# Will this change to a Trainium2 kernel pass its check?

The kernel runs 3 model parts in a row (pe, gru, lumina) on the 8 cores of one Trainium2 chip. It is written with Tile and Bass and kept as a source tree under src/, which a build step joins into one file. The check builds it, runs it in the instruction-level simulator with the race detector on, and compares the outputs with a reference. The source before the change passes.

## The change

~~~diff
--- a/src/common/results.py
+++ b/src/common/results.py
@@ -1,5 +1,5 @@
 from src.common.names import BF, CORES
-RUN = 2048
+RUN = 4096
 class Rows:
     def __init__(self, k, name, rows, width):
         self.name, self.pieces = name, []
--- a/src/schedule.py
+++ b/src/schedule.py
@@ -20,7 +20,7 @@
         angles = lumina.Angles(k)
         g, late, early = gru.run(k, entry, [lambda: None, lambda: lumina.prefetch_late(k)])
         x = enter.norm_and_send(k, g, late)
-    with passage(k, "project", plan.PROJECT_USE, (y0,), (y1,)):
+    with passage(k, "project", plan.PROJECT_USE, (), (y0, y1)):
         ones = enter.blank(k)
         wide, narrow = mlp.rows(k, y)
         k.pe.after(k.dve, narrow)
@@ -31,16 +31,17 @@
         turns, v = lumina.project_heads(k, angles.mark, ones)
         y1.send(k, 64, 32, sb.g_y1[0:32, 1], (k.act, late[1]))
         y1.send(k, 0, 64, sb.g_y1[0:64, 0], (k.act, early()[1]))
-        y0.arrived(k, k.sp)
-    y0.store(k, k.outs[0], 10, 0)
-    with passage(k, "heads", plan.HEADS_USE, (y1,)):
+    with passage(k, "heads", plan.HEADS_USE):
         lumina.weigh_heads(k, turns, v)
-        y1.arrived(k, k.sp)
-    y1.store(k, k.outs[1], 6, 0)
-    with passage(k, "middle", plan.MIDDLE_USE):
+    with passage(k, "middle", plan.MIDDLE_USE, (y0, y1)):
         x2 = lumina.middle(k, x)
+        for out in (y0, y1):
+            out.arrived(k, k.sp)
+        k.x.arrived(k.sp, "h2b")
         warm(k, banks.of("warm_wo2"), 12)
         tables.use(k, tables.SILU)
+    y0.store(k, k.outs[0], 10, 0)
+    y1.store(k, k.outs[1], 6, 0)
     with passage(k, "tail", plan.TAIL_USE, (y2,)):
         mlp_of_lumina.run(k, x2, lambda cols, ready: y2.send(k, 0, 32, sb.l_yn[:, cols], ready, cols=cols))
         k.x.departed(k.pool, k.x.sent)
~~~

## Review

The diff moves the arrived calls of y0 and y1 into the "middle" passage and their store calls behind it, adds a wait for h2b on SP, changes the tuples given to the passages and raises RUN to 4096. This look opens the file of the second hunk, src/schedule.py, around all its hunks. In which order do the passages, sends, arrivals and stores stand before the change?

~~~text
$ cat -n src/schedule.py | sed -n '1,60p'
1	from concourse import mybir
2	from src.common import banks, tables
3	from src.common.results import Rows
4	from src.common.sections import passage, trunk
5	from src.common.warm import warm
6	from src.gru import layer as gru
7	from src.lumina import enter, plan
8	from src.lumina import layer as lumina
9	from src.lumina import mlp as mlp_of_lumina
10	from src.pe import layer as pe
11	from src.pe import mlp
12	def run(k):
13	    with k.tc.manual_schedule(engines={mybir.EngineType.SP}):
14	        stages(k)
15	def stages(k):
16	    sb = k.sb
17	    y0, y1, y2 = Rows(k, "y0", 160, 1024), Rows(k, "y1", 96, 768), Rows(k, "y2", 32, 1536)
18	    with trunk(k, "trunk"):
19	        y, entry = pe.run(k)
20	        angles = lumina.Angles(k)
21	        g, late, early = gru.run(k, entry, [lambda: None, lambda: lumina.prefetch_late(k)])
22	        x = enter.norm_and_send(k, g, late)
23	    with passage(k, "project", plan.PROJECT_USE, (y0,), (y1,)):
24	        ones = enter.blank(k)
25	        wide, narrow = mlp.rows(k, y)
26	        k.pe.after(k.dve, narrow)
27	        angles.make(k)
28	        k.x.arrived(k.pool, enter.NALL[1])
29	        y0.send(k, 0, 128, sb.pe_y0n[:, 0], (k.act, wide))
30	        y0.send(k, 128, 32, sb.pe_y0n[0:32, 1], (k.dve, narrow))
31	        turns, v = lumina.project_heads(k, angles.mark, ones)
32	        y1.send(k, 64, 32, sb.g_y1[0:32, 1], (k.act, late[1]))
33	        y1.send(k, 0, 64, sb.g_y1[0:64, 0], (k.act, early()[1]))
34	        y0.arrived(k, k.sp)
35	    y0.store(k, k.outs[0], 10, 0)
36	    with passage(k, "heads", plan.HEADS_USE, (y1,)):
37	        lumina.weigh_heads(k, turns, v)
38	        y1.arrived(k, k.sp)
39	    y1.store(k, k.outs[1], 6, 0)
40	    with passage(k, "middle", plan.MIDDLE_USE):
41	        x2 = lumina.middle(k, x)
42	        warm(k, banks.of("warm_wo2"), 12)
43	        tables.use(k, tables.SILU)
44	    with passage(k, "tail", plan.TAIL_USE, (y2,)):
45	        mlp_of_lumina.run(k, x2, lambda cols, ready: y2.send(k, 0, 32, sb.l_yn[:, cols], ready, cols=cols))
46	        k.x.departed(k.pool, k.x.sent)
47	        y2.arrived(k, k.sp)
48	    y2.store(k, k.outs[2], 2, 0)
~~~

The stages run trunk, project, heads, middle, tail, and line 39 stores y1 before the middle passage begins at line 40. Rows is imported from src.common.results, where the diff raises RUN. What do Rows, send, arrived and store do with RUN and with semaphores?

~~~text
$ cat -n src/common/results.py | sed -n '1,60p'
1	from src.common.names import BF, CORES
2	RUN = 2048
3	class Rows:
4	    def __init__(self, k, name, rows, width):
5	        self.name, self.pieces = name, []
6	        self.buf = k.nc.dram_tensor(f"rows_{name}", [CORES, rows, width], BF)
7	        self.got = k.tc.alloc_semaphore(f"got_{name}")
8	    def send(self, k, at, n, src, *ready, cols=slice(None)):
9	        key = f"{self.name}_{at}_{cols.start or 0}"
10	        for line, mark in ready:
11	            k.pool.after(line, mark)
12	        k.x.send(key, self.buf[:, at : at + n, cols], src, repeat="R p f -> S R p f")
13	        self.pieces.append(key)
14	    def arrived(self, k, line):
15	        for key in self.pieces:
16	            k.x.arrived(line, key)
17	        line.e.clobber_nop([line.e.lower_ap(self.buf[:, :, :])])
18	        line.e.nop().then_inc(self.got, 1)
19	    def store(self, k, out, blocks, first):
20	        n = CORES * 16
21	        dst = out[first * n : (first + blocks) * n, :].rearrange("(i c b) d -> i c (b d)", c=CORES, b=16)
22	        src = self.buf[:, 16 * first : 16 * (first + blocks), :].rearrange("c (i b) d -> i c (b d)", b=16)
23	        for i in range(blocks):
24	            k.nc.sync.dma_start(out=dst[i], in_=src[i], cond=k.pid < 1, max_dma_last_dim=RUN)
~~~

The src/schedule.py lines showed passage taking a use list and up to two tuples of Rows, and the diff changes those tuples; the import at line 4 points to src/common/sections.py. What do the fourth and fifth arguments of passage do, and when does a passage end?

~~~text
$ cat -n src/common/sections.py | sed -n '1,60p'
1	from contextlib import contextmanager
2	def trunk(k, name):
3	    return k.tc.tile_critical(name=name)
4	@contextmanager
5	def passage(k, name, uses, rows=(), sends=()):
6	    fin = k.tc.alloc_semaphore(f"fin_{name}")
7	    lines = (k.pe, k.act, k.dve, k.pool)
8	    done = {(fin, len(lines)): [*k.sb.whole(uses), *(r.buf[:, :, :] for r in sends)]}
9	    done |= {(r.got, 1): [r.buf[:, :, :]] for r in rows}
10	    with k.tc.tile_critical(name=name, done=done):
11	        yield
12	        for line in lines:
13	            line.after(line, line.n)
14	            line.e.nop().then_inc(fin, 1)
~~~

In src/common/sections.py lines 8-9, sends puts a buffer under the passage's fin semaphore at 4, and rows puts it under got at 1; lines 12-14 end a passage with four engine nops, SP not among them. src/common/results.py lines 15-16 leave the waits for the pieces to k.x. Where are k.x, its send, arrived and departed defined?

~~~text
$ cat -n src/common/exchange.py | sed -n '1,60p'
1	class Exchange:
2	    def __init__(self, tc, nc):
3	        self.tc, self.nc = tc, nc
4	        self.left, self.sent = tc.alloc_semaphore("exchange_left"), 0
5	        self.came = {}
6	    def send(self, key, dst, src, behind=None, **pattern):
7	        if behind:
8	            self.arrived(*behind)
9	        sem = self.tc.alloc_semaphore(f"came_{key}")
10	        self.nc.gpsimd.remote_dma_broadcast_einops(dst, src, sem, self.left, **pattern)
11	        self.sent += self.nc.gpsimd.remote_dma_broadcast_local_sem_inc
12	        self.came[key] = (sem, 16)
13	        return self.sent
14	    def gather(self, key, dst, src, behind=None):
15	        return self.send(key, dst, src, behind, repeat="R p f -> S p R f")
16	    def scatter(self, key, dst, src, behind=None):
17	        return self.send(key, dst, src, behind, rearrange="R p S f -> S p R f")
18	    def arrived(self, line, key):
19	        sem, value = self.came[key]
20	        if line.seen.get(key, 0) < value:
21	            line.e.wait_ge(sem, value)
22	            line.seen[key] = value
23	    def departed(self, line, sent):
24	        if line.seen.get("left", 0) < sent:
25	            line.e.wait_ge(self.left, sent)
26	            line.seen["left"] = sent
~~~

src/common/exchange.py lines 9-22 show that arrived waits for 16 on a semaphore made per key, which must already stand in came. The diff adds a wait for key "h2b" on SP. Where over src/ are keys like h2 sent and waited, and where are arrived, departed, done= and other users of SP or the sync queue?

~~~text
$ grep -rnE 'h2|\.arrived\(|departed\(|done=|k\.sp\b|\.sync\b|USE\b' src
src/main.py:17:        self.pool, self.sp = Line(tc, nc.gpsimd, "pool"), Line(tc, nc.sync, "sp")
src/pe/output.py:27:        k.x.arrived(k.pe, f"mix{j}")
src/pe/output.py:47:        sb.k_eps[:, 0:1], BANKS_NORM, sb.pe_h2[:, :, :], lambda i: vectors.col(k, "pe_g_m", i), lambda i: vectors.col(k, "pe_b_m", i), idle,
src/pe/layer.py:28:    loads.x[TILES - 1].done(k.sp)
src/pe/layer.py:36:    k.sp.after(k.dve, projected.turns[2, 0].done)
src/pe/layer.py:42:    k.x.arrived(k.sp, "mix2")
src/pe/layer.py:55:    h2 = output.run(k, x_mark, s, idle)
src/pe/layer.py:57:    act, x2_mark = mlp.up(k, h2, (mod.BANK, mod.send(k, k.mod, h2)))
src/pe/layer.py:60:        k.x.departed(line, k.x.sent)
src/pe/mlp.py:19:            inst = nc.tensor.matmul(ps, lhsT=sb.w_up[:, j // 4, c, (j % 4) * P : (j % 4 + 1) * P], rhs=sb.pe_h2[:, c], start=(c == 0), stop=(c == KC - 1))
src/pe/plan.py:40:    ("pe_h2", A0 + 15360, (P, 8, 160), BF, "wo", "up"),
src/pe/load.py:6:        batches[t].load(k.nc.sync, k.sb.pe_x[:, t], k.ins["pe_x"][t * 128 : (t + 1) * 128, :])
src/pe/load.py:9:        batch.load(k.nc.sync, k.sb.pe_angn[:, i], k.ins[name][:, :].rearrange("(t p) d -> p t d", p=128))
src/pe/load.py:14:    batch.load(nc.sync, sb.pe_xo[:, 0], mine[0:1, 0:8].squeeze(0))
src/pe/load.py:15:    batch.load(nc.sync, sb.pe_xo[0:32, 1], mine[0:1, 8:10].squeeze(0))
src/schedule.py:23:    with passage(k, "project", plan.PROJECT_USE, (y0,), (y1,)):
src/schedule.py:28:        k.x.arrived(k.pool, enter.NALL[1])
src/schedule.py:34:        y0.arrived(k, k.sp)
src/schedule.py:36:    with passage(k, "heads", plan.HEADS_USE, (y1,)):
src/schedule.py:38:        y1.arrived(k, k.sp)
src/schedule.py:40:    with passage(k, "middle", plan.MIDDLE_USE):
src/schedule.py:44:    with passage(k, "tail", plan.TAIL_USE, (y2,)):
src/schedule.py:46:        k.x.departed(k.pool, k.x.sent)
src/schedule.py:47:        y2.arrived(k, k.sp)
src/common/sections.py:10:    with k.tc.tile_critical(name=name, done=done):
src/common/results.py:16:            k.x.arrived(line, key)
src/common/results.py:24:            k.nc.sync.dma_start(out=dst[i], in_=src[i], cond=k.pid < 1, max_dma_last_dim=RUN)
src/common/vectors.py:42:    ins, engine = k.ins, k.nc.sync
src/common/exchange.py:8:            self.arrived(*behind)
src/common/exchange.py:23:    def departed(self, line, sent):
src/lumina/reduce.py:9:    k.x.departed(line, k.send_free)
src/lumina/reduce.py:21:    k.x.arrived(k.pe, f"{key}{half}")
src/lumina/output.py:37:        k.x.gather(f"h2{'ab'[half]}", sb.l_h2all[:, :, chunks].rearrange("p r c t -> p r (c t)"), sb.l_h2[:, chunks].rearrange("p c t -> p (c t)"), (k.pool, "att1"))
src/lumina/output.py:40:        sb.k_eps[:, 1:2], BANKS_NORM, sb.l_h2[:, :, :], sb.l_g2[:, :], mod.vector(k, SHIFT_M, 0, KC), lambda i: warm(k, BANK_SPARE, (4, 8)[i]), gather,
src/lumina/layer.py:6:    k.sp.after(k.pe, k.pe.n)
src/lumina/mlp.py:15:            k.x.arrived(k.pe, ("h2a", "h2b")[c // 6])
src/lumina/mlp.py:16:            inst = nc.tensor.matmul(gate, lhsT=sb.l_w_gate[:, c, j * P : (j + 1) * P], rhs=sb.l_h2all[:, :, c], start=(c == 0), stop=(c == KC - 1))
src/lumina/mlp.py:22:            inst = nc.tensor.matmul(up, lhsT=sb.l_w_up[:, c, j * P : (j + 1) * P], rhs=sb.l_h2all[:, :, c], start=(c == 0), stop=(c == KC - 1))
src/lumina/mlp.py:42:            reduce.send(k, "ff", spreads, "h2b")
src/lumina/plan.py:32:    ("l_h2all", V0 + 6144, (P, 8, 12, 32), BF, "l_in", "l_ff"),
(48 lines in all)
~~~

The grep shows src/lumina/output.py line 37 sending h2a and h2b with a wait on Pool for att1, src/lumina/mlp.py line 15 waiting for both on PE, and src/lumina/layer.py line 6 placing an SP wait on PE. When is half 1 of that gather issued within middle, and on what does it wait?

~~~text
$ cat -n src/lumina/output.py | sed -n '1,60p'
1	from src.common import banks, norm
2	from src.common.names import P
3	from src.common.warm import warm
4	from src.lumina import mod, reduce
5	from src.lumina.config import GATE_A, KC, OWN, SHIFT_M, TOKENS, WIDTH, XC
6	BANKS, BANKS_SUM, BANKS_NORM, BANK_SPARE = (banks.of(n) for n in ("part", "sum", "l_norm", "warm_wo2"))
7	def partials(k, mixed):
8	    nc, sb = k.nc, k.sb
9	    spreads = []
10	    for h in range(3):
11	        k.pe.after(k.dve, mixed[h])
12	    for i in range(2):
13	        k.stream.wait(k.pe, f"l_w_o{i}")
14	    for m in range(KC):
15	        ps = sb.bank(BANKS[m % 4])[:, 0:TOKENS]
16	        cols = slice(m * P, (m + 1) * P)
17	        if m >= 4:
18	            k.pe.after(*spreads[m - 4])
19	        nc.tensor.matmul(ps, lhsT=sb.l_w_o[:, 0, cols], rhs=sb.l_mix[:, 0], start=True, stop=False)
20	        mark = k.pe.mark(nc.tensor.matmul(ps, lhsT=sb.l_w_o[0:64, 1, cols], rhs=sb.l_mix[0:64, 1], start=False, stop=True))
21	        spreads.append(reduce.spread(k, m, ps, mark))
22	        if m % reduce.HALF == reduce.HALF - 1:
23	            reduce.send(k, "att", spreads, "nallb")
24	def finish(k, x_mark):
25	    nc, sb = k.nc, k.sb
26	    warm(k, BANK_SPARE, 5)
27	    k.dve.after(k.act, x_mark)
28	    for half in range(2):
29	        chunks = slice(reduce.HALF * half, reduce.HALF * (half + 1))
30	        x2 = sb.l_x2[:, chunks]
31	        reduce.gated(k, "att", half, BANKS_SUM[half], GATE_A, x2)
32	        k.dve.mark(nc.vector.tensor_add(sb.l_x2b[:, chunks], x2, sb.l_xT[:, :, :]))
33	        x2_mark = k.dve.mark(nc.vector.tensor_add(x2, x2, sb.l_xT[:, :, :]))
34	    def gather(half, mark):
35	        chunks = slice(6 * half, 6 * half + 6)
36	        k.pool.after(k.dve, mark)
37	        k.x.gather(f"h2{'ab'[half]}", sb.l_h2all[:, :, chunks].rearrange("p r c t -> p r (c t)"), sb.l_h2[:, chunks].rearrange("p c t -> p (c t)"), (k.pool, "att1"))
38	    norm.short_norm(
39	        k, x2_mark, sb.l_x2[:, :, :], sb.l_x2b[:, :, :], sb.l_c[:, :, :], sb.l_sq2[:, :, :], sb.l_rstd[:, 1], sb.l_rstd[:, 0], KC, OWN, WIDTH,
40	        sb.k_eps[:, 1:2], BANKS_NORM, sb.l_h2[:, :, :], sb.l_g2[:, :], mod.vector(k, SHIFT_M, 0, KC), lambda i: warm(k, BANK_SPARE, (4, 8)[i]), gather,
41	    )
42	    return x2_mark
~~~

The grep of src/ pointed also to src/lumina/layer.py, where line 6 waits on SP for PE. What do middle and prefetch_late put on SP and the sync queue?

~~~text
$ cat -n src/lumina/layer.py | sed -n '1,60p'
1	from src.lumina import attention, enter, load, mod, output, project
2	def prefetch_early(k):
3	    for key, out, in_ in load.projection_weights(k):
4	        k.stream.push(key, out, in_, [(k.pe, k.up_done[7])])
5	def prefetch_late(k):
6	    k.sp.after(k.pe, k.pe.n)
7	    for key, out, in_ in load.mlp_weights(k):
8	        k.stream.push(key, out, in_, [(k.pe, k.down_done)])
9	class Angles:
10	    def __init__(self, k):
11	        self.batch, self.mark = enter.load_angles(k), None
12	    def make(self, k):
13	        self.mark = enter.tables(k, self.batch)
14	def project_heads(k, angles, ones):
15	    return project.run(k, enter.spread(k, mod.gains(k)), angles, ones)
16	def weigh_heads(k, turns, v):
17	    output.partials(k, attention.run(k, turns, v))
18	def middle(k, x):
19	    return output.finish(k, x)
~~~

src/lumina/layer.py and output.py show no SP instruction in middle itself; h2b is sent on Pool after att1 and a DVE mark. The hazards are RUN 4096 breaking a DMA limit; y0 and y1 readers losing got; project's done mapping; a semaphore count; SP blocked at h2b. Where in the libraries do max_dma_last_dim and the done argument stand?

~~~text
$ grep -rnE 'max_dma_last_dim|def tile_critical|done_map|done: |done\.items|def clobber_nop|critical.*done|DMA_MAX|max_desc' lib/concourse
(library or docs, not printed)
~~~

The grep in lib/concourse pointed to tile_rust.pyi lines 849-854 for tile_critical with done, to bass_primitives_rust.pyi line 410 and bass_core_rust.pyi line 749 for max_dma_last_dim, and to sdma_sim.py line 81 for the descriptor maximum. What must done cover, and which semaphore does a later reader of y0 or y1 wait on?

~~~text
$ cat -n lib/concourse/tile_rust.pyi | sed -n '846,925p'
(library or docs, not printed)
~~~

tile_rust.pyi lines 849-855 only give the signature; they did not show what done must cover or what a later reader waits on. What do the docs say of tile_critical with done?

~~~text
$ grep -rnE 'done=|`done`|done map|max_dma_last_dim|wait_critical_data_deps|clobber_nop|MAX_BD|descriptor.{0,60}(65536|64 ?K|limit|at most)' docs
(library or docs, not printed)
~~~

The grep pointed to docs/trainium-docs/programming-models/02-tile.md lines 118-180, which divide the ordering under done= between Tile and the kernel and count values from a section's entry. Does a body in which y0 and y1 are clobbered in one section after being sent in another, with fin listed, keep its order?

~~~text
$ cat -n docs/trainium-docs/programming-models/02-tile.md | sed -n '135,185p'
(library or docs, not printed)
~~~

02-tile.md line 153 answers: under done=, a body instruction is held until what came before on its tensors is done, and later code that hangs on how the body used a listed tile waits for that tile's value. By line 160 the drains stay, with a warning, when a tensor written by the context or placed by alloc_sbuf_tensor_at is missing from done=, or when the body has a sem_clear or dma_reset. Moving y0 to sends and both clobbers to middle fits that. Which lines issue DMA, push the stream, set send_free or define the USE lists?

~~~text
$ grep -rnE 'stream\.push|dma_start|nc\.sync|k\.sp\b|send_free|_USE =|class Stream|gather\(\w+,|EngineType' src
src/main.py:17:        self.pool, self.sp = Line(tc, nc.gpsimd, "pool"), Line(tc, nc.sync, "sp")
src/main.py:19:        self.up_done, self.send_free = {}, 0
src/pe/layer.py:28:    loads.x[TILES - 1].done(k.sp)
src/pe/layer.py:30:        k.stream.push(key, out, in_)
src/pe/layer.py:36:    k.sp.after(k.dve, projected.turns[2, 0].done)
src/pe/layer.py:39:        k.stream.push(key, out, in_)
src/pe/layer.py:42:    k.x.arrived(k.sp, "mix2")
src/pe/layer.py:44:        k.stream.push(key, out, in_, [free])
src/pe/layer.py:46:    k.stream.push(*mod_loads[3], [(k.dve, x_mark)])
src/pe/load.py:6:        batches[t].load(k.nc.sync, k.sb.pe_x[:, t], k.ins["pe_x"][t * 128 : (t + 1) * 128, :])
src/pe/load.py:9:        batch.load(k.nc.sync, k.sb.pe_angn[:, i], k.ins[name][:, :].rearrange("(t p) d -> p t d", p=128))
src/pe/load.py:14:    batch.load(nc.sync, sb.pe_xo[:, 0], mine[0:1, 0:8].squeeze(0))
src/pe/load.py:15:    batch.load(nc.sync, sb.pe_xo[0:32, 1], mine[0:1, 8:10].squeeze(0))
src/gru/layer.py:9:            k.stream.push(key, out, in_, [(k.pe, mark)])
src/schedule.py:13:    with k.tc.manual_schedule(engines={mybir.EngineType.SP}):
src/schedule.py:34:        y0.arrived(k, k.sp)
src/schedule.py:38:        y1.arrived(k, k.sp)
src/schedule.py:47:        y2.arrived(k, k.sp)
src/common/lines.py:23:        engine.dma_start(out=out, in_=in_).then_inc(self.sem, 16)
src/common/stream.py:2:class Stream:
src/common/stream.py:14:        self.sp.e.dma_start(out=out, in_=in_).then_inc(self.sems[lane], 16)
src/common/results.py:24:            k.nc.sync.dma_start(out=dst[i], in_=src[i], cond=k.pid < 1, max_dma_last_dim=RUN)
src/common/vectors.py:42:    ins, engine = k.ins, k.nc.sync
src/common/exchange.py:14:    def gather(self, key, dst, src, behind=None):
src/lumina/reduce.py:9:    k.x.departed(line, k.send_free)
src/lumina/output.py:34:    def gather(half, mark):
src/lumina/layer.py:4:        k.stream.push(key, out, in_, [(k.pe, k.up_done[7])])
src/lumina/layer.py:6:    k.sp.after(k.pe, k.pe.n)
src/lumina/layer.py:8:        k.stream.push(key, out, in_, [(k.pe, k.down_done)])
src/lumina/mlp.py:29:    k.send_free = k.x.sent
src/lumina/plan.py:61:PROJECT_USE = (
src/lumina/plan.py:65:HEADS_USE = ("k_mats", "k_minus", "l_qa", "l_ka", "l_va", "l_m2", "l_PT", "l_lnr", "l_rl", "l_mix", "l_w_o", "l_send", "l_recv")
src/lumina/plan.py:66:MIDDLE_USE = ("k_mats", "k_eps", "l_mod", "l_g2", "l_recv", "l_x2", "l_xT", "l_x2b", "l_c", "l_sq2", "l_rstd", "l_h2", "l_h2all")
src/lumina/plan.py:67:TAIL_USE = (
~~~

The grep answers that stream pushes stand in src/pe/layer.py, src/gru/layer.py and src/lumina/layer.py, and that src/lumina/mlp.py line 29 sets send_free. HEADS_USE and MIDDLE_USE are printed; PROJECT_USE and TAIL_USE only by their first lines. The descriptor limit was not opened, and the overwriters of the send sources stay unread. Does the changed kernel pass the check?

## Verdict

1. The change moves the SP waits, clobbers and got increments of y0 and y1 into middle, adds an SP wait for h2b, issues both stores afterwards and doubles RUN.
2. Stores reading early: before, each store waited for got, which followed the came waits (results.py 15-18). The middle passage now lists both buffers under got at 1, incremented once each; the project passage lists both under fin at 4 (sections.py 8-14). By 02-tile.md lines 153-161 the clobbers wait for fin and the stores for got. Closed.
3. SP blocked at h2b, the weightiest risk: output.py 34-37 sends h2b from Pool after a DVE mark and att1. In schedule.py the SP work after the trunk is arrivals and stores; the pushes found lie in the layers' code and the late prefetch is called in the trunk. Nothing read in middle needs later SP work, so no cycle appears. Closed on those lines.
4. Semaphores: exchange.py 18-22 waits for 16 on one semaphore per key; a second waiter changes no count. Closed.
5. Send sources: got orders the row buffers, not SBUF, so no guard seen is lost; the overwriters were not read. Open, likely harmless.
6. RUN: store rows hold 16 times 1024, 768 or 1536 elements. The code behind the limit was not read; likely harmless.

Forecast: passes.

## The check

~~~text
tile_stack_pe_gru_lumina.py: 46 modules, 1838 lines
Relative error of output 0 in the simulator: 2.944e-03
Relative error of output 1 in the simulator: 3.911e-03
Relative error of output 2 in the simulator: 4.373e-03
1 passed
~~~

## What the pass rests on

The check passed, with relative errors of 2.944e-03, 3.911e-03 and 4.373e-03, which answers the question but does not show why. The moved stores rest on the came waits of results.py lines 15-16 in the middle passage. This try empties the piece lists of y0 and y1 just before those calls, while clobber, got and the h2b wait stay. Does the check still pass without the came waits?

The SP waits on the came semaphores of y0 and y1 order the remote writes from all cores into rows_y0 and rows_y1 before the clobber, and thereby before the stores that follow got. With the piece lists emptied, got still rises to 1 and Tile still waits for fin of the project passage, but fin counts engine nops and no arrivals. The h2b wait stays on SP, yet it is another semaphore. The store reads, or the clobber, should then be unordered with remote writes.

~~~diff
--- a/src/schedule.py
+++ b/src/schedule.py
@@ -36,6 +36,7 @@
     with passage(k, "middle", plan.MIDDLE_USE, (y0, y1)):
         x2 = lumina.middle(k, x)
         for out in (y0, y1):
+            out.pieces.clear()
             out.arrived(k, k.sp)
         k.x.arrived(k.sp, "h2b")
         warm(k, banks.of("warm_wo2"), 12)
~~~

The build should succeed and the race detector likely reports a RaceCondition on rows_y0 or rows_y1 between a remote write and the SP clobber or store, since the h2b wait likely does not order those writes.

~~~text
tile_stack_pe_gru_lumina.py: 46 modules, 1839 lines
E   concourse.bass_interp.WorkerRaceCondition: Worker process crashed during simulation: 1 (exit code 1)
E   Worker 1 raised bass_rust.RaceCondition: Multi-core race on rows_y0: prior op issued by core 0, current op issued by core 0 (detected on core 0)
E   READ(rows_y0) without proper synchronization with prior op WRITE(rows_y0) that updates came_y0_0_0 to 2, but this READ only waited on came_y0_0_0 >= 0. The current op is SDMA packets on HWDGE queue of SP (qSPDynamicHW) engines 0,1,2,3,4,5,6,7 (#79 on engine 0).
E   Prior Instruction I-3475 :  PL RemoteDMABroadcastHostgenTriggerAnt wait:S[line_act]>=171 out=[dt.bfloat16@rows_y0_set:[[1, 1], [1, 1277952]]] in=[dt.bfloat16@timed_kernel/pe_y0n_154_set:[[2048, 128], [1, 1024]]] contiguous_bytes=2048 remote_sem=141 remote_sem_name=came_y0_0_0 local_sem_update=SyncUpdate(sync_type='semaphore', id=112, ant_name='exchange_left', update_mode='sem-add-imm', update_value=16, update_reg=None) src_stride_d=0 src_stride_i=262144 src_stride_j=0 dst_stride_s=327680 dst_stride_i=2048 dst_stride_j=0 dim_i=128 dim_j=1 dst_shared=False cce=0 cce_dtype=0 replica_group_size=8 port_peer_only=False  layer=timed_kernel
E   Current Instruction I-3964 :  SP DMACopy wait:S[got_y0]>=1 out=[dt.bfloat16@out_0_set:R[SP_tmp_4468][[16384, 8], [2048, 8], [1, 2048]], R64[SP_bcreg1_lo:SP_bcreg1_hi]] in=[dt.bfloat16@rows_y0_set:[[163840, 8], [2048, 8], [1, 2048]], R64[SP_bcreg1_lo:SP_bcreg1_hi]] queue=qSPDynamicHW mode=Copy oob_is_err=False cce_op=AluOpType.bypass single_packet=False ant_dge_precooked=False  update:S[DMAHW0_88]+=16 layer=timed_kernel
E   Prior WRITE AP: PhysicalAccessPattern(ap=[[1024, 128], [1, 1024]], offset=0, dtype=dt.bfloat16, dynamic_ap_info=None, memref='rows_y0', memsetref='rows_y0_set', shape_register=None, bass_ap=None)
E   Current READ AP: PhysicalAccessPattern(ap=[[163840, 8], [2048, 8], [1, 2048]], offset=0, dtype=dt.bfloat16, dynamic_ap_info=None, memref='rows_y0', memsetref='rows_y0_set', shape_register=None, bass_ap=None)
E   Shadow view of prior WRITE:1999
E   Shadow view of current READ:2364
E   Prior Instruction Traceback:
E     File "test_sim_stack_pe_gru_lumina.py", line 1161, in test_tile_stack_pe_gru_lumina
E       _rtest()
E     File "test_sim_stack_pe_gru_lumina.py", line 867, in test_tile_stack_pe_gru_lumina
E       _ret = tile_stack_pe_gru_lumina_kernel(tc, ins, outs)
E     File "src/main.py:35, in tile_stack_pe_gru_lumina_kernel
E       schedule__run(k)
E     File "src/schedule.py:14, in schedule__run
E       schedule__stages(k)
E     File "src/schedule.py:29, in schedule__stages
E       y0.send(k, 0, 128, sb.pe_y0n[:, 0], (k.act, wide))
E     File "src/common/results.py:12, in send
E       k.x.send(key, self.buf[:, at : at + n, cols], src, repeat="R p f -> S R p f")
E     File "src/common/exchange.py:10, in send
E       self.nc.gpsimd.remote_dma_broadcast_einops(dst, src, sem, self.left, **pattern)
E     File "concourse/bass.py", line 830, in remote_dma_broadcast_einops
E   Current Instruction Traceback:
E     File "test_sim_stack_pe_gru_lumina.py", line 1161, in test_tile_stack_pe_gru_lumina
E       _rtest()
E     File "test_sim_stack_pe_gru_lumina.py", line 867, in test_tile_stack_pe_gru_lumina
E       _ret = tile_stack_pe_gru_lumina_kernel(tc, ins, outs)
E     File "src/main.py:35, in tile_stack_pe_gru_lumina_kernel
E       schedule__run(k)
E     File "src/schedule.py:14, in schedule__run
E       schedule__stages(k)
E     File "src/schedule.py:44, in schedule__stages
E       y0.store(k, k.outs[0], 10, 0)
E     File "src/common/results.py:24, in store
E       k.nc.sync.dma_start(out=dst[i], in_=src[i], cond=k.pid < 1, max_dma_last_dim=common_results__RUN)
E   caused by RuntimeError: in instruction I-3964: OpDebugInfo(OpDebugInfoData { op_name: None, tensorizer_id: None, filename: Some("tile_stack_pe_gru_lumina.py"), lineno: Some(153), bass_funcname: Some("common_results__Rows.store"), kernel_name: Some("test_tile_stack_pe_gru_lumina:timed_kernel"), 
1 failed
~~~

## Why

The changed kernel passed with the stores of y0 and y1 behind the middle passage: Rows.arrived in src/common/results.py still makes SP wait for each piece's came semaphore before it raises got, and the passage lists both buffers under got at 1. The try removed just those came waits for y0 and y1. The y0 store still waited for got_y0 at 1, yet the race detector raised RaceCondition on rows_y0: this read had waited on came_y0_0_0 only for 0. SP's h2b wait, left in place, did not prevent that. The runs do not isolate the new fin and got listings, the raised RUN or y1.

To carry away: in these runs, storing rows held where SP's came waits preceded the got increment, and failed where got rose without them.

Read before the verdict: src/schedule.py:1-60, src/common/results.py:1-60, src/common/sections.py:1-60, src/common/exchange.py:1-60, src/lumina/output.py:1-60, src/lumina/layer.py:1-60, lib/concourse/tile_rust.pyi:846-925, docs/trainium-docs/programming-models/02-tile.md:135-185.
